# Will this change to a Trainium2 kernel pass its check?

The kernel runs 4 model parts in a row (falcon, t5enc, olmo, t5dec) on the 8 cores of one Trainium2 chip. It is written with Tile and Bass and kept as a source tree under src/, which a build step joins into one file. The check builds it, runs it in the instruction-level simulator with the race detector on, and compares the outputs with a reference. The source before the change passes.

## The change

~~~diff
--- a/src/common/plan.py
+++ b/src/common/plan.py
@@ -8,13 +8,14 @@
     ),
     "falcon.down": ((32, 201.875),),
     "t5enc.o": (
+        (8, 16),
         (28, 32), (56, 64), (84, 92),
         (139, 163),
         (192, 197),
         (201.875, TOP),
     ),
     "t5enc.g": (
-        (8, 16), (32, 56),
+        (32, 56),
         (64, 84), (163, 183),
         (183, 192), (197, 201.875),
     ),
--- a/src/olmo/attention.py
+++ b/src/olmo/attention.py
@@ -101,5 +101,5 @@
         ps = s.bank(banks[h], [P, P], F32, "mx")
         accumulate(nc, ps[:], ((s.v[r][:, h * E : (h + 1) * E], s.pts[i][h][:, r, :]) for r in range(i + 1)))
         affine(nc, engine, mt[:, h, :], ps[:])
-    s.ex.gather(f"mix{i}", s.mix_all[i][:].rearrange("p r h t -> p r (h t)"), flat(mt[:]), **BY_RANK)
+    s.ex.gather(f"mix{i}", s.mix_all[i].rearrange("p r h t -> p r (h t)"), flat(mt[:]), **BY_RANK)
 
--- a/src/olmo/ffn.py
+++ b/src/olmo/ffn.py
@@ -47,13 +47,13 @@
 def down_sum(s, ps, i, lo, ks):
     w = lambda k: s.wd[k // 2][:, k % 2, lo : lo + ps.shape[1]]
     pairs = [(s.hT[k][:, i * P : (i + 1) * P], w(k)) for k in ks]
-    accumulate(s.nc, ps[:], pairs, start=ks[0] == 0, stop=ks[-1] == FT - 1)
+    accumulate(s.nc, ps[:], pairs, start=0 in ks, stop=ks[-1] == FT - 1)
 def down_copy(s, ps, i, n, c=0):
     w = ps.shape[1]
     affine(s.nc, "dve" if (n + c) % 2 and i == 0 else "act", s.part[i][n][:, c * w : (c + 1) * w], ps[:])
 def down_late_last(s, i, ns, banks):
     ps = {n: s.bank(b, [P, 512], F32, "dn") for n, b in zip(ns, banks)}
-    for ks in (range(0, 4), range(4, 6), range(6, FT)):
+    for ks in ((4, 5, 0, 1), (2, 3), (6, 7)):
         for n in ns:
             down_sum(s, ps[n], i, n * 512, ks)
             if ks[-1] == FT - 1:
--- a/src/olmo/final.py
+++ b/src/olmo/final.py
@@ -1,4 +1,4 @@
-from src.common.base import ALU, F32, P, flat
+from src.common.base import ALU, F32, P
 from src.common.exchange import SPREAD
 from src.common.handover import Rows
 from src.common.norms import rsqrt_on_act, square_sum
@@ -30,7 +30,7 @@
     rsqrt_on_act(nc, st[:, 1:2], tot[:], D, EPS)
     v.scalar_tensor_tensor(out=out, in0=t, scalar=st[:, 1:2], in1=s.late[:, i, :], op0=ALU.mult, op1=ALU.add)
 def rows_for_all(s):
-    s.rows = Rows([flat(s.mix_all[0][:])], 1, D)
+    s.rows = Rows([s.rows_all], 1, D)
     s.ex.gather("rows0", s.rows[0], s.rows0[:], group="rows", **SPREAD)
 def store_rows_for_all(s):
     store_on_rank0(s, [(s.out[0:P, :], s.rows[0])])
--- a/src/olmo/kernel.py
+++ b/src/olmo/kernel.py
@@ -16,13 +16,14 @@
     DEPTH, State, down_loads, early_steps, gate_up_loads, landings, load_pool_library, load_wo, make_late_constants,
     spread_angles, spread_gains, tiles,
 )
+from src.t5enc.plan import spare_landings
 def make(program, before):
     s = State(program)
     take(s, before, "o")
     return s, early_steps(s, before)
 def queries_keys_values(s, before, tail):
     take_over(s, before, "g", (EARLY_HEAP, *HEAPS))
-    tiles(s, before.rows)
+    tiles(s, before.rows, spare_landings(before))
     s.ex.open(sets(tail.sets), landings(s, tail.landings))
     load_pool_library(s)
     s.nc.scalar.preload_act_table_set("natural_log_exp_and_others")
@@ -105,10 +106,10 @@
 def output_projection(s, tail):
     s.ys = []
     x_part(s, 0, range(4), (0, 1, 2, 3))
-    tail("D4 C3", *lent(s, 4, 5))
+    tail("D4", *lent(s, 4, 5))
     o_project(s, 0, (6, 7))
     o_project(s, 1, (4, 5))
-    tail("D5", *lent(s, 6, 7))
+    tail("C3 D5", *lent(s, 6, 7))
     x_part(s, 1, range(4), (4, 5, 6, 7))
     s.sent = s.ex.settle("y")
     tail("T4 T5 R3")
@@ -126,7 +127,7 @@
     for q, engine in enumerate(("act", "act", "dve", "dve")):
         y_part(s, 1, q, engine)
     tail("C4 C5 R4 R5")
-    s.stream.load(gate_up_loads(s, 4) + down_loads(s), after=s.sent, depth=DEPTH)
+    s.stream.load(gate_up_loads(s, 4) + down_loads(s, (0, 1, 3)), after=s.sent, depth=DEPTH)
     take(s, before, "d")
     early[0].act(None)
     s.x.own_rows(s, s.sbuf("xown", [P, NT, CW])[:], TOK)
--- a/src/olmo/oproj.py
+++ b/src/olmo/oproj.py
@@ -2,7 +2,7 @@
 from src.common.exchange import BY_RANK
 from src.common.norms import rsqrt_on_act, square_sum
 from src.common.psum import add_turned, affine
-from src.olmo.config import CW, D, EPS, H, KT, N_CORES, YC, YW
+from src.olmo.config import CW, D, EPS, H, KT, N_CORES, NT, YC, YW
 def o_project(s, i, banks):
     nc = s.nc
     ps = [s.bank(b, [P, P], F32, "y") for b in banks]
@@ -18,7 +18,8 @@
         d = slice((1 - c) * P, (2 - c) * P)
         nc.vector.tensor_tensor(out=yb[:, d], in0=ps[1 - c][:], in1=s.ga[:, d], op=ALU.mult)
     s.ys.append(ys)
-    s.ex.gather(f"y{i}", s.y_all[i][:], ys[:], group="y", **BY_RANK)
+    s.ex.broadcast(f"y{i}", s.y_all[i][:], ys[:], group="y", **BY_RANK)
+    s.ex.arrive(f"y{i}", hold=i == NT - 1)
 def x_part(s, i, qs, banks):
     for q, b in zip(qs, banks):
         ps = s.x2ps[i, q] = s.bank(b, [P, 4, P], F32, "x2")
--- a/src/olmo/plan.py
+++ b/src/olmo/plan.py
@@ -6,7 +6,7 @@
     **in_a_row(139, wg0=4096, wu0=4096, wg1=4096, wu1=4096, wg2=4096, wu2=4096),
     **in_a_row(64, wg3=4096, wu3=4096, wu4=4096, wg6=8192), "wg4": 84,
     **in_a_row(163, wg5=4096, wu5=4096, wu6=8192),
-    "wd0": 0, "wd1": 16, "wd2": 40, "wd3": 32,
+    "wd0": 0, "wd1": 16, "wd2": 8, "wd3": 32,
     **in_a_row(194, grow=1536, gm8=512, ang4=1024),
     **in_a_row(205.875, comb=544, sel4=32),
     **in_a_row(192, ones=256, rep8=256, zeros=256, junk=512),
@@ -15,7 +15,6 @@
     ),
     "late": 183,
     **in_a_row(197, part_all1_2=1024, part_all1_3=1024, gm=512, ysend0=544, ysend1=544, blk=512, fold=288),
-    "mix_all0": 8, "mix_all1": 12,
     **in_a_row(
         40, y_all0=4160, y_all1=4160, part_all0=4096, y_own0=544, y_own1=544,
         ssq_all=512, part_all1_0=1024, part_all1_1=1024,
--- a/src/olmo/tiles.py
+++ b/src/olmo/tiles.py
@@ -1,4 +1,4 @@
-from src.common.base import ALU, BF16, F32, P
+from src.common.base import ALU, BF16, F32, P, cut_in, flat
 from src.common.constants import ones_where
 from src.common.handover import Step, load_step
 from src.common.layer import Layer
@@ -35,15 +35,16 @@
     fold = s.sbuf("fold", [P, P + 8])
     g.memset(fold[:, :8], 0.0)
     ones_where(g, fold[:, 8:], [[-1, P]], 0, 8, range(0, P * N_CORES, P))
-def tiles(s, x):
+def tiles(s, x, mixed):
     s.x = x
     s.sbuf("ssq_all", [4 * N_CORES, P], F32)
-    s.mix_all = s.several("mix_all", NT, [P, N_CORES, H, P])
+    s.mix_all = [view.rearrange("p r (h t) -> p r h t", h=H) for view in mixed]
     s.y_all = s.several("y_all", NT, [P, N_CORES, YW], F32)
     s.y_own = s.several("y_own", NT, [P, YW], F32)
     s.sbuf("part_all0", [P, N_CORES, CW])
     s.part_all1 = s.several("part_all1_", 4, [P, 512])
-    s.out_all = s.mix_all[1][:].rearrange("p r h t -> p r (h t)")
+    s.rows_all, s.out_all = (flat(t[:]).bitcast(BF16)[:, 0:D] for t in s.y_all)
+    s.out_all = cut_in(s.out_all, N_CORES)
     s.sbuf("xT", [P, KT, T])
     s.sbuf("stat", [P, 4], F32)
     s.sbuf("rsc", [P, 4], F32)
@@ -57,15 +58,16 @@
         out=s.rsc[:, 0:1], in0=s.const.minus_half[:, 0:1], scalar1=1.0, scalar2=None, op0=ALU.mult
     )
 def landings(s, more):
-    shared = [s.ssq_all, *s.mix_all, *s.y_all, *s.y_own, s.part_all0, *s.part_all1]
+    shared = [s.ssq_all, *s.y_all, *s.y_own, s.part_all0, *s.part_all1]
     return [t[:] for t in shared] + more
 def early_steps(s, before):
-    s.w, s.wgu, s.wgu_tile = {}, {}, {}
+    s.w, s.wgu, s.wgu_tile, s.wd = {}, {}, {}, {}
     weights = [load_step(s, m, lambda m=m: attention_weights(s, m), 1.0, depth=DEPTH) for m in ("w_q", "w_k", "w_v")]
     return [
         *weights, load_step(s, "small", lambda: small_loads(s)), Step("constants", lambda _: make_constants(s)),
         load_step(s, "gate_up", lambda: gate_up_loads(s, 0), 2.0, depth=DEPTH),
         load_step(s, "gate_up_on", lambda: gate_up_loads(s, 1), 1.0, depth=DEPTH),
+        load_step(s, "down2", lambda: down_loads(s, (2,)), 1.0, depth=DEPTH),
     ]
 def small_loads(s):
     ins = s.ins
@@ -119,8 +121,8 @@
         for r in range(lo, hi):
             s.wgu[j, r], s.wgu_tile[j, r] = t[:, r - lo, :, :], t
     return loads
-def down_loads(s):
-    s.wd = s.several("wd", 4, [P, 2, D])
+def down_loads(s, qs):
+    s.wd |= {q: s.tile(f"wd{q}", [P, 2, D]) for q in qs}
     src = s.ins["w_down"].rearrange("(q p i) n -> p q (i n)", p=P, i=2)
-    return [Load(s.wd[q][:].rearrange("p i n -> p (i n)"), src[:, q, :], [s.wd[q][:]]) for q in range(4)]
+    return [Load(s.wd[q][:].rearrange("p i n -> p (i n)"), src[:, q, :], [s.wd[q][:]]) for q in qs]
 
--- a/src/t5dec/plan.py
+++ b/src/t5dec/plan.py
@@ -15,9 +15,9 @@
     "g_c_row": 179, "g_m_row": 179.5,
     **{f"memT{n}": at for n, at in enumerate((139, 143, 147, 151, 155, 159, 84, 88))},
     "hT": 16, "squares": 20,
-    "wco": 8,
-    "mix1_all": 116, "u1_all": 46, "mix2_all": 50, "u2_all": 26, "outg": 132, "rows1": 136, "rows2": 136.5,
-    "hid_all": 36,
+    "wco": 40,
+    "mix1_all": 116, "u1_all": 8, "mix2_all": 50, "u2_all": 26, "outg": 132, "rows1": 136, "rows2": 136.5,
+    "hid_all0": 12, "hid_all1": 14, "hid_all2": 36, "hid_all3": 38, "hid_all4": 54,
     "wg0": 92, "wu0": 97, "wg1": 102, "wu1": 56,
     "wg2": 163, "wu2": 168, "wg3": 173, "wu3": 178,
     **{f"wd{n}": at for n, at in enumerate((16, 18.5, 21, 23.5, 72, 74.5, 84, 86.5))},
@@ -26,7 +26,7 @@
     **{f"{name}{n}": 147 + 0.5 * (3 * n + i) for n in range(5) for i, name in enumerate(("gs", "gl", "us"))},
 })
 EARLY_HEAP = (32, 36)
-HEAPS = ((30, 32), (137, 139), (54, 56), (183, TOP))
+HEAPS = ((30, 32), (137, 139), (183, TOP))
 SETS = Block(
     ["mix1", "u1", "q1", *(f"mem{n}" for n in range(4)), "mix20", "mix21", "u20", "u21", "q2",
      *(f"h{n}" for n in range(5)), "out0", "out1", "near", "far"],
--- a/src/t5enc/plan.py
+++ b/src/t5enc/plan.py
@@ -58,6 +58,8 @@
     return e.block2("part", i - 1) if i < 4 else e.block3("part")
 def mix_view(e, i):
     return e.block("mix", i - 2) if i > 1 else e.mix01[:, i, :].rearrange("p (r f) -> p r f", r=8)
+def spare_landings(e):
+    return [e.block("part", 0), e.block2("part", 0)]
 def xy_view(e, i):
     return cut_in(e.xy[i][:], 8)
 def out_view(e, i):
@@ -80,6 +82,6 @@
     A8 M3 A9 N4 P10 P11 X1 M4 A10 A11 F0 N5 O2 O3 M5
 """
 FEED_FORWARD = """
-    F1 X2 F2 F3 X3 O4 O5 X4 F4 X5 G1 Z0 Z1 Z2 Z5 D0 T0 G2 C0 R0 Z3 D1 T1 G3 C1 R1 Z6 W0 D2 T2 G4 W1 Z4 G5
+    F1 X2 F2 F3 X3 O4 O5 X4 F4 X5 G1 Z0 Z1 Z2 Z5 D0 T0 G2 C0 R0 Z3 D1 T1 G3 C1 R1 Z6 W0 D2 T2 G4 W1 Z7 Z4 G5
 """
 
~~~

## Review

The diff moves olmo landings onto t5enc part blocks, splits t5dec hid_all, loads wd2 early and changes the y exchange from gather to broadcast plus arrive. Which files make up src/?

~~~text
$ wc -l src/*
     1 src/NAME
   206 src/build.py
   105 src/common/arena.py
    20 src/common/base.py
    36 src/common/constants.py
   117 src/common/exchange.py
    44 src/common/handover.py
    40 src/common/layer.py
    36 src/common/norms.py
    19 src/common/ordering.py
    30 src/common/plan.py
   155 src/common/planner.py
    58 src/common/psum.py
    54 src/common/routes.py
    32 src/common/sections.py
    21 src/common/softmax.py
    51 src/common/stream.py
   126 src/falcon/attention.py
    21 src/falcon/config.py
    56 src/falcon/kernel.py
   107 src/falcon/mlp.py
    69 src/falcon/oproj_ln2.py
    51 src/falcon/plan.py
   115 src/falcon/project.py
   110 src/falcon/start.py
    86 src/falcon/tokens.py
    36 src/main.py
   104 src/olmo/attention.py
    29 src/olmo/config.py
    60 src/olmo/ffn.py
    43 src/olmo/final.py
   191 src/olmo/kernel.py
    53 src/olmo/oproj.py
    32 src/olmo/plan.py
   125 src/olmo/tiles.py
    39 src/t5dec/config.py
   105 src/t5dec/cross.py
    46 src/t5dec/ffn.py
   137 src/t5dec/kernel.py
    49 src/t5dec/memory.py
    92 src/t5dec/plan.py
    40 src/t5dec/project.py
   112 src/t5dec/self_attention.py
    43 src/t5enc/attention.py
    28 src/t5enc/config.py
    77 src/t5enc/ffn.py
   134 src/t5enc/kernel.py
    84 src/t5enc/plan.py
    58 src/t5enc/project.py
    94 src/t5enc/tiles.py
    58 src/t5enc/wo.py
  3635 total
~~~

The listing shows 51 files, among them common/plan.py, common/planner.py, common/arena.py and one plan.py per layer. How does common/exchange.py implement gather, broadcast, arrive and hold?

~~~text
$ cat -n src/common/exchange.py | sed -n '1,80p'
1	from contextlib import ExitStack
2	from concourse import bass
3	from src.common.base import CORES, ENG, WHOLE_CHIP
4	from src.common.ordering import note_own_send, skip_own_sends, skip_triggers
5	from src.common.routes import address, arms
6	BY_RANK = dict(repeat="R p f -> S p R f")
7	ROWS = dict(repeat="R p f -> S (R p) f")
8	SPREAD = dict(repeat="R (i j) f -> S (R i) (j f)", sizes={"i": 16, "j": 8})
9	class Block:
10	    def __init__(self, sets, groups=(), like=()):
11	        self.sets, self.groups, self.like = list(sets), list(groups), dict(like)
12	        assert len(set(self.sets)) == len(self.sets) and set(self.like) <= set(self.sets)
13	        self.slots = len(self.sets) - len(self.like) + len(self.groups)
14	class Set:
15	    def __init__(self, slot):
16	        self.slot, self.triggers = slot, []
17	        self.forget()
18	    def expect(self, count, into, ranks=range(CORES)):
19	        for rank in ranks:
20	            self.owed[rank] += count
21	            self.into[rank].append(into)
22	    def forget(self):
23	        self.owed, self.into = dict.fromkeys(range(CORES), 0), {r: [] for r in range(CORES)}
24	class Group:
25	    def __init__(self, slot):
26	        self.slot, self.due, self.sources = slot, dict.fromkeys(range(CORES), 0), {r: [] for r in range(CORES)}
27	    def note(self, rank, source, count):
28	        self.due[rank] += count
29	        self.sources[rank].append(source)
30	class Exchange:
31	    def __init__(self, tc):
32	        self.tc, self.nc, self.cc, self._open = tc, tc.nc, None, None
33	    def open(self, block, landings):
34	        assert self._open is None, "the block before is still open"
35	        self._open, landings = ExitStack(), list(landings)
36	        self.cc = self._open.enter_context(
37	            self.tc.collective(replica_groups=WHOLE_CHIP, sems=block.slots, shared_outs=landings)
38	        )
39	        free, self._sets = iter(self.cc.sems), {}
40	        for name in block.sets:
41	            shared = name in block.like
42	            self._sets[name] = Set(self._sets[block.like[name]].slot if shared else next(free))
43	        self._groups = {name: Group(next(free)) for name in block.groups}
44	    def close(self):
45	        for name in self._groups:
46	            self.settle(name)
47	        owing = [name for name, one in self._sets.items() if any(one.owed.values())]
48	        assert not owing, f"nobody awaits {owing}"
49	        self._open.close()
50	        self._open = None
51	    def broadcast(self, name, dst, src, *, group=None, **pattern):
52	        one, group = self._sets[name], group and self._groups[group]
53	        one.expect(self.cc.remote_dma_broadcast_einops(
54	            dst, src, remote_sem=one.slot, local_sem=group.slot if group else None, **pattern
55	        ), dst)
56	        one.triggers.append(self.cc.last_trigger.ins)
57	        note_own_send(self.tc, self.cc.last_trigger.ins)
58	        if group:
59	            for rank in range(CORES):
60	                group.note(rank, src, self.nc.gpsimd.remote_dma_broadcast_local_sem_inc)
61	    def arrive(self, name, into=None, hold=False):
62	        one = self._sets[name]
63	        owed, landed = set(one.owed.values()), one.into[0]
64	        assert len(owed) == 1, f"{name} brings the cores different counts: {one.owed}"
65	        one.forget()
66	        return self.cc.wait_inc(one.slot, *owed, acquire=landed if into is None else into, block_collective=hold)
67	    def arrive_on(self, rank, *names):
68	        for one in (self._sets[name] for name in names):
69	            self.cc.wait_inc(one.slot, one.owed[rank], acquire=one.into[rank])
70	    def forget(self, *names):
71	        for name in names:
72	            self._sets[name].forget()
73	    def gather(self, name, dst, src, **how):
74	        self.broadcast(name, dst, src, **how)
75	        return self.arrive(name)
76	    def skip_own(self, name, inst):
77	        skip_triggers(self.tc, inst.ins, self._sets[name].triggers)
78	    def send(self, name, moves, *, group=None, then=None, apart=False):
79	        group, plans = group and self._groups[group], {rank: moves(rank) for rank in range(CORES)}
80	        set_of = lambda rank: self._sets[name(rank) if callable(name) else name]
~~~

exchange.py lines 51 to 75 show gather is broadcast followed by arrive with hold false; arrive passes hold as block_collective to wait_inc. How does olmo/kernel.py order output_projection and what follows it?

~~~text
$ cat -n src/olmo/kernel.py | sed -n '79,158p'
79	    scores(s, 0)
80	    open_scores(s, 1, (6, 0))
81	    scores(s, 1)
82	    row_max(s, 0, 0)
83	    row_max(s, 0, 1)
84	    exponents(s, 0, 0)
85	    exponents(s, 0, 1)
86	    row_max(s, 1, 0)
87	    project(s, s.vps[1], "w_v", 1, range(5, 11))
88	    s.keep_warm(1, 1)
89	    normalize(s, 0, 0)
90	    normalize(s, 0, 1)
91	    exponents(s, 1, 0)
92	    row_max(s, 1, 1)
93	    exponents(s, 1, 1)
94	    probs_T(s, 0, (4, 1))
95	    mix_heads(s, 0, (2, 3))
96	    project(s, s.vps[1], "w_v", 1, range(11, KT))
97	    s.nc.scalar.copy(s.v[1][:], s.vps[1][:])
98	    s.x2T = s.over("x2T", [P, KT, T], kib=0)
99	    s.keep_warm(1, 0)
100	    normalize(s, 1, 0)
101	    normalize(s, 1, 1)
102	    probs_T(s, 1, (4, 5))
103	    mix_heads(s, 1, (6, 7))
104	    make_late_constants(s)
105	def output_projection(s, tail):
106	    s.ys = []
107	    x_part(s, 0, range(4), (0, 1, 2, 3))
108	    tail("D4 C3", *lent(s, 4, 5))
109	    o_project(s, 0, (6, 7))
110	    o_project(s, 1, (4, 5))
111	    tail("D5", *lent(s, 6, 7))
112	    x_part(s, 1, range(4), (4, 5, 6, 7))
113	    s.sent = s.ex.settle("y")
114	    tail("T4 T5 R3")
115	def hidden(s, before, tail, early):
116	    take(s, before, "down")
117	    s.space.end_heap(*in_bytes(HEAPS[0])[0])
118	    s.space.more_heap(*in_bytes(LATE_HEAP))
119	    y_norm(s, 0)
120	    for q, engine in enumerate(("act", "act", "dve", "dve")):
121	        y_part(s, 0, q, engine)
122	    first, second = range(0, 4), range(4, 8)
123	    gate_up_open(s, first)
124	    gate_up(s, first, range(0, 6), slice(0, P))
125	    y_norm(s, 1)
126	    for q, engine in enumerate(("act", "act", "dve", "dve")):
127	        y_part(s, 1, q, engine)
128	    tail("C4 C5 R4 R5")
129	    s.stream.load(gate_up_loads(s, 4) + down_loads(s), after=s.sent, depth=DEPTH)
130	    take(s, before, "d")
131	    early[0].act(None)
132	    s.x.own_rows(s, s.sbuf("xown", [P, NT, CW])[:], TOK)
133	    gate_up(s, first, range(0, 6), slice(P, T))
134	    gate_up_open(s, second)
135	    gate_up(s, second, range(0, 6))
136	    gate_up(s, range(0, 8), range(6, 14))
137	    s.nc.scalar.preload_act_table_set("silu_and_others")
138	    finish_hidden(s, range(14, KT))
139	    for i in range(NT):
140	        s.ex.broadcast("part0", s.y_own[i][:], s.ys[i][:], group="parts", rearrange="R (S t) c -> S (t R) c")
141	def down_and_final(s, early, units, start):
142	    early[1].act(None)
143	    s.nc.scalar.preload_act_table_set("natural_log_exp_and_others")
144	    s.late = s.tile("late", [P, 4, CW], F32)
145	    s.part = [[s.over(f"part{i}_{n}", [P, 512], kib=12 + 4 * i + n) for n in range(4)] for i in range(NT)]
146	    s.sbuf("rows0", [P, CW])
147	    def send_part(n, name, cols=slice(0, 512)):
148	        into, rows = s.part_all1[n][:, cols], s.part[1][n][:, cols]
149	        s.ex.broadcast(name, into, rows, group="parts", rearrange="R (S t) f -> S (R t) f")
150	    s.own_ss = {}
151	    down_late_last(s, 0, (0, 1, 2), (0, 1, 2))
152	    for n in range(4):
153	        if n == 3:
154	            down(s, 0, n, (n,))
155	        for b in (2 * n, 2 * n + 1):
156	            cols = slice((b - 2 * n) * CW, (b - 2 * n + 1) * CW)
157	            rows = s.part[0][n][:, cols]
158	            s.ex.broadcast("part0", s.part_all0[b::8, :, :], rows, group="parts", rearrange="R (S t) c -> S t R c")
~~~

kernel.py line 129 loads the remaining weights after s.sent; part tiles at line 145 use over with kib 12 to 19. Where does t5enc/plan.py place part, mix, xy and the out views?

~~~text
$ cat -n src/t5enc/plan.py | sed -n '1,80p'
1	from src.common.arena import in_a_row, places, slots
2	from src.common.base import BF16, F32, P, cut_in
3	from src.common.exchange import Block
4	from src.t5enc.config import DC, KT_D, NT, N_NEXT, N_PB, N_PT, N_SN, SSQ_GROUPS, T
5	EARLY_HEAP, HEAP = (31, 32), (194, 201.875)
6	PLACES = places(dict(
7	    w_k=0, w_q=8, w_v=16, qt=28,
8	    w_d0=0, w_d1=16,
9	    xy=32,
10	    w_o=56, w_g=64, kt=84, xres=87, **in_a_row(90, mixq0=512, mixq1=512, mixt0=512, mixt1=512),
11	    mix01=92, hid=92,
12	    **in_a_row(92, res2=512, res3=512, res4=512, res5=512),
13	    block=100, block2=120, block3=132, scratch=139, w_u=163, bias=183, v=201.875,
14	    **in_a_row(
15	        183, gu0=512, gu1=512, gu2=512, gl0=256, gl1=256, gl2=256, rb2_0=512, rb2_1=512,
16	        outp0=512, outp1=512, sst0=512, sst1=512, res0=512, res1=512,
17	    ),
18	))
19	BLOCK, BLOCK2, BLOCK3, SCRATCH = 20 * 1024, 12 * 1024, 7 * 1024, 24 * 1024
20	IN_BLOCK = dict(
21	    mix=(slots(0, NT - 2, 4096), [8, 2 * P], BF16),
22	    xt=((0,), [KT_D // 2, T], BF16),
23	    pout=(slots(0, 2, 4096), [8, DC], BF16),
24	    half=((8192,), [4, DC], F32),
25	    part=((12288, 16384), [8, DC], BF16),
26	    rb=((12288,), [T], F32),
27	    xs=((16384,), [NT, DC], BF16),
28	)
29	IN_BLOCK2 = dict(
30	    xt=((0,), [KT_D // 2, T], BF16),
31	    part=(slots(0, 3, 4096), [8, DC], BF16),
32	)
33	IN_BLOCK3 = dict(
34	    part=((0,), [8, DC], BF16),
35	    xyraw=((4096,), [2, T], BF16),
36	)
37	_PB = N_SN * T * 4
38	_PT = _PB + N_PB * T * 2
39	IN_SCRATCH = dict(
40	    sn=(slots(0, N_SN, T * 4), [T], F32),
41	    pb=(slots(_PB, N_PB, T * 2), [NT, P], BF16),
42	    pt=(slots(_PT, N_PT, T * 2), [NT, P], BF16),
43	    junk=((_PT,), [8 * DC], BF16),
44	)
45	START_BANKS = (5, 6, 7, 0, 1, 2, 3, 4)
46	PT_BANKS, O_BANK, FREE_BANK, SCORE_BANKS = (0, 1), 2, 3, (4, 6)
47	HAND_OVER_BANKS = (4, 5, 6, 7, 3)
48	KINDS = dict(mix=NT, xy=NT, part=3, out=2, ssq=len(SSQ_GROUPS))
49	SETS = Block([(kind, i) for kind, n in KINDS.items() for i in range(n)])
50	TAIL_SETS = [(kind, i) for kind in ("part", "out") for i in range(KINDS[kind], NT)]
51	def landings(e):
52	    return in_blocks(e) + [t[:] for t in (e.mix01, *e.xy, *e.ssq)]
53	def in_blocks(e):
54	    return [e.xs[:, NT - 1, DC - 16 :], e.xt[1][:, 0, 0:16], e.xyraw[:, 0, 0:16]]
55	def part_view(e, i):
56	    if i in (0, NT - 1):
57	        return e.block("part", 1 if i == 0 else 0)
58	    return e.block2("part", i - 1) if i < 4 else e.block3("part")
59	def mix_view(e, i):
60	    return e.block("mix", i - 2) if i > 1 else e.mix01[:, i, :].rearrange("p (r f) -> p r f", r=8)
61	def xy_view(e, i):
62	    return cut_in(e.xy[i][:], 8)
63	def out_view(e, i):
64	    return xy_view(e, i) if i < N_NEXT else part_view(e, i - 2)
65	def ssq_group(i):
66	    return next(n for n, group in enumerate(SSQ_GROUPS) if i in group)
67	def ssq_view(e, i):
68	    n = ssq_group(i)
69	    view = e.ssq[n][:].rearrange("p (r k c) -> p r k c", r=8, c=32)
70	    return view[:, :, SSQ_GROUPS[n].index(i), :]
71	START = """
72	    T0 U0 B1 T1 U1 B1 K0 T2 R0 K1 E R1 U2 E T3 K2 R2 E U3 T4 K3 R3 U4 E T5 K4 R4 K5 E U5
73	    R5 E Q0 V0
74	"""
75	ATTENTION = """
76	    L0 S0 Q2 S1 Q1 P0 V5 S2 V1 P1 V4 S3 V3 P2 S4 V2 L1 P3 S5 A0 Q3 A1 N0 P4 M0 A2 P5 S6 Q4 S7 A3 N1
77	    Q5 P6 M1 S8 A4 Y0 P7 Y3 A5 S9 N2 O0 P8 A6 X0 S10 H1 A7 M2 N3 P9 S11 O1
78	"""
79	HAND_OVER = """
80	    A8 M3 A9 N4 P10 P11 X1 M4 A10 A11 F0 N5 O2 O3 M5
~~~

t5enc/plan.py lines 53 to 64 show block part 0 also serves part_view(5) and block2 part 0 serves part_view(1). Hazards: mix landings shared with tail parts; wd2 at 8 KiB; outputs in y_all. How does t5enc/ffn.py use part, out and tail steps?

~~~text
$ cat -n src/t5enc/ffn.py | sed -n '1,77p'
1	from src.common.base import ACTF, ALU, P, cut_in, flat
2	from src.common.exchange import BY_RANK
3	from src.common.psum import accumulate, add_turned, affine, product, times_row
4	from src.common.routes import rows_to_rank0, store_on_rank0
5	from src.common.sections import gated_tiles
6	from src.common.stream import cut
7	from src.t5enc.config import DC, NF, NT, N_NEXT
8	from src.t5enc.plan import out_view, part_view, ssq_group, xy_view
9	from src.t5enc.wo import ffn_columns
10	def ffn_up(e, i, j):
11	    nc, bank = e.nc, e.next_bank()
12	    gate_and_up(e, bank, i, j)
13	    n = NF * i + j
14	    gu, g = e.gu[n % 3], e.gl[n % 3]
15	    def activate():
16	        times_row(nc, cut_in(gu[:], 2), cut_in(bank[:, 0 : 2 * P], 2), e.rb2[i % 2][:])
17	        nc.scalar.activation(out=g[:], in_=gu[:, 0:P], func=ACTF.Gelu_apprx_tanh)
18	    def gate():
19	        nc.vector.tensor_tensor(hid_column(e, i, j), g[:], gu[:, P : 2 * P], ALU.mult)
20	    return activate, gate
21	def gate_and_up(e, bank, i, j):
22	    xy = xy_view(e, i).rearrange("p r (m t) -> p (r m) t", m=2)
23	    for half, w in ((0, e.w_g), (1, e.w_u)):
24	        last = product(e.nc, bank[:, half * P : (half + 1) * P], w[:, :, j * P : (j + 1) * P], xy)
25	    return last
26	def hid_column(e, i, j):
27	    return e.hid[i][:, j * P : (j + 1) * P]
28	def ffn_unit(e, i):
29	    nc, banks = e.nc, [e.next_bank() for _ in range(NF)]
30	    done = {
31	        ("sum", NF): [e.w_g, e.w_u, e.xy[i]],
32	        ("scale", NF): [*banks, e.rb2[i % 2]],
33	        ("gate", NF): [],
34	        ("product", NF): [*e.gu, *e.gl, e.hid[i]],
35	    }
36	    if i + 1 < NT:
37	        done["product", 3] = [e.ssq[ssq_group(i + 1)], e.sst[(i + 1) % 2]]
38	    gu, gl = lambda j: e.gu[j % 3], lambda j: e.gl[j % 3]
39	    with e.relay.section(done):
40	        gated_tiles(
41	            e.relay, nc, NF, 3,
42	            products=lambda j: gate_and_up(e, banks[j], i, j),
43	            scale=lambda j: times_row(nc, cut_in(gu(j)[:], 2), cut_in(banks[j][:, 0 : 2 * P], 2), e.rb2[i % 2][:]),
44	            activate=lambda j: nc.scalar.activation(out=gl(j)[:], in_=gu(j)[:, 0:P], func=ACTF.Gelu_apprx_tanh),
45	            multiply=lambda j: nc.vector.tensor_tensor(hid_column(e, i, j), gl(j)[:], gu(j)[:, P : 2 * P], ALU.mult),
46	            beside=lambda j: ffn_columns(e, i + 1) if j == 3 and i + 1 < NT else None,
47	        )
48	def down(e, i):
49	    nc, out, bank = e.nc, flat(e.block("pout", i)), e.next_bank()
50	    residual = [e.xyraw[:, m, i * P : (i + 1) * P] for m in range(2)]
51	    add_turned(nc, cut_in(bank[:, 0:DC], 2), residual, e.const.ident[:], True, True)
52	    e.res[i] = e.tile(f"res{i}", [P, DC])
53	    affine(nc, "act", e.res[i][:], bank[:, 0:DC])
54	    for n in range(4):
55	        bank, cols = e.next_bank(), slice(512 * n, 512 * n + 512)
56	        pairs = ((hid_column(e, i, k), e.w_d[k][:, cols]) for k in range(NF))
57	        e.last_matmul = accumulate(nc, bank[:], pairs)
58	        affine(nc, "dve" if n == 3 else "act", out[:, cols], bank[:])
59	def send_partials(e, i):
60	    e.ex.broadcast(("part", i), part_view(e, i), e.block("pout", i), rearrange="R p S f -> S p R f")
61	    e.ex.arrive(("part", i))
62	def combine(e, i):
63	    part, half = part_view(e, i), e.block("half")
64	    add = lambda out, a, b: e.nc.vector.tensor_tensor(out, a, b, ALU.add)
65	    e.arrived = add(half, part[:, 0:4, :], part[:, 4:8, :])
66	    add(half[:, 0:2, :], half[:, 0:2, :], half[:, 2:4, :])
67	    add(half[:, 0, :], half[:, 0, :], half[:, 1, :])
68	    add(own_rows(e, i), half[:, 0, :], e.res[i][:])
69	def own_rows(e, i):
70	    return e.outp[i % 2][:] if i < N_NEXT else out_view(e, i)[:, 0, :]
71	def send_out(e, i):
72	    if i < N_NEXT:
73	        e.ex.gather(("out", i), out_view(e, i), own_rows(e, i), **BY_RANK)
74	    else:
75	        rows_to_rank0(e.ex, ("out", i), own_rows(e, i), lambda r: out_view(e, i)[:, r, :])
76	def store_out(e, i):
77	    store_on_rank0(e, cut(e.out[i * P : (i + 1) * P, :], flat(out_view(e, i)), 1024))
~~~

ffn.py lines 60 to 76 show part, half, own rows and out landings: tile 5 lands in block part 0, tile 3 sends its output through part_view(1). Which lines in src touch the olmo landings, hid_all, u1_all, wco, wd2's holder and the early list?

~~~text
$ grep -rnE 'mix_all|y_all|out_all|rows_all|hid_all|u1_all|wco|s\.wd|early\[|last_rows|HEAPS' src
src/main.py:34:    t5dec.self_attention(d, c, lambda: olmo.last_rows(c))
src/t5dec/plan.py:18:    "wco": 8,
src/t5dec/plan.py:19:    "mix1_all": 116, "u1_all": 46, "mix2_all": 50, "u2_all": 26, "outg": 132, "rows1": 136, "rows2": 136.5,
src/t5dec/plan.py:20:    "hid_all": 36,
src/t5dec/plan.py:29:HEAPS = ((30, 32), (137, 139), (54, 56), (183, TOP))
src/t5dec/ffn.py:30:def down_matmuls(st, n, ps, hid_all):
src/t5dec/ffn.py:37:        st.sums(ps[h][:], [(hid_all[:, s, :], w)], start=n == 0 and s == 0, stop=n == 4 and s == 7)
src/t5dec/kernel.py:13:from src.t5dec.plan import EARLY_HEAP, HEAPS, SETS, State, by_core, down, early_steps, ffn
src/t5dec/kernel.py:31:    for name in ("mix1_all", "u1_all"):
src/t5dec/kernel.py:35:    st.hid_all = st.several("hid_all", 5, [P, N_CORES, T])
src/t5dec/kernel.py:39:    st.arriving = [*(st.t[n] for n in ("mix1_all", "u1_all", "rows1", "rows2")), *st.mix2_all, *st.u2_all, *st.hid_all]
src/t5dec/kernel.py:52:def self_attention(st, before, last_rows):
src/t5dec/kernel.py:53:    take_over(st, before, "rows", HEAPS, banks=((2, 4), (5, 8)))
src/t5dec/kernel.py:60:    st.ex.open(SETS, [*(t[:] for t in landings), before.out_all])
src/t5dec/kernel.py:71:    last_rows()
src/t5dec/kernel.py:77:            gather_direct(st, "u1", u[:], st.t["u1_all"], "gathered")
src/t5dec/kernel.py:82:    loads = ffn(st, 0) + ffn(st, 1) + by_core(st, "wco") + ffn(st, 2) + ffn(st, 3) + down(st, DOWN_AHEAD)
src/t5dec/kernel.py:92:    cross_attention(st, slots(st.t["u1_all"][:]), st.t["rows1"], lambda order: memory_units(st, order), send)
src/t5dec/kernel.py:97:    x2, sq2 = project_residual(st, "co", "wco", halves, st.x1, st.x1g, st.t["g_m"], (2, 4), send_u2)
src/t5dec/kernel.py:119:        gather_direct(st, f"h{n}", hid[:], st.hid_all[n], "gathered")
src/t5dec/kernel.py:122:        down_matmuls(st, n, dps, st.hid_all[n])
src/t5dec/kernel.py:124:    seen += [*st.arriving[1:], st.t["wcv"], st.t["wco"]]
src/olmo/final.py:33:    s.rows = Rows([flat(s.mix_all[0][:])], 1, D)
src/olmo/final.py:38:    rows_to_rank0(s.ex, "near", s.out_all[:, 0, :], lambda r: s.out_all[:, r, :], far="far")
src/olmo/final.py:42:        return out, s.out_all[:, lo : lo + n, :]
src/olmo/plan.py:18:    "mix_all0": 8, "mix_all1": 12,
src/olmo/plan.py:20:        40, y_all0=4160, y_all1=4160, part_all0=4096, y_own0=544, y_own1=544,
src/olmo/plan.py:26:EARLY_HEAP, HEAPS, LATE_HEAP = (76, 84), ((188, 192), (193.25, 194)), (24, 28)
src/olmo/attention.py:104:    s.ex.gather(f"mix{i}", s.mix_all[i][:].rearrange("p r h t -> p r (h t)"), flat(mt[:]), **BY_RANK)
src/olmo/ffn.py:48:    w = lambda k: s.wd[k // 2][:, k % 2, lo : lo + ps.shape[1]]
src/olmo/oproj.py:12:            nc.tensor.matmul(ps[c][:], s.mix_all[i][:, k // H, k % H, :], w, start=k == 0, stop=k == KT - 1)
src/olmo/oproj.py:21:    s.ex.gather(f"y{i}", s.y_all[i][:], ys[:], group="y", **BY_RANK)
src/olmo/oproj.py:29:    ya = s.y_all[i]
src/olmo/tiles.py:41:    s.mix_all = s.several("mix_all", NT, [P, N_CORES, H, P])
src/olmo/tiles.py:42:    s.y_all = s.several("y_all", NT, [P, N_CORES, YW], F32)
src/olmo/tiles.py:46:    s.out_all = s.mix_all[1][:].rearrange("p r h t -> p r (h t)")
src/olmo/tiles.py:60:    shared = [s.ssq_all, *s.mix_all, *s.y_all, *s.y_own, s.part_all0, *s.part_all1]
src/olmo/tiles.py:123:    s.wd = s.several("wd", 4, [P, 2, D])
src/olmo/tiles.py:125:    return [Load(s.wd[q][:].rearrange("p i n -> p (i n)"), src[:, q, :], [s.wd[q][:]]) for q in range(4)]
src/olmo/kernel.py:14:from src.olmo.plan import EARLY_HEAP, HEAPS, LATE_HEAP, sets
(49 lines in all)
~~~

The grep shows hid_all built by several at t5dec/kernel.py line 35, the open at line 60 with before.out_all, last_rows at line 71, and wco loading at line 82. In what order do they run against olmo's last reads?

~~~text
$ cat -n src/t5dec/kernel.py | sed -n '17,96p'
17	    self_softmax, self_v, x_scales, x_squares, x_transposed,
18	)
19	def make(program, before):
20	    st = State(program)
21	    return st, early_steps(st, before)
22	def early_units(st, before, order):
23	    if not st.lent:
24	        st.lent = True
25	        take_banks(st, before, (0, 2), (4, 5))
26	    memory_units(st, order)
27	def _tiles(st):
28	    sb = st.sb
29	    for n in range(OWN_TILES, RT):
30	        memory_tile(st, n)
31	    for name in ("mix1_all", "u1_all"):
32	        sb(name, [P, N_CORES, 2, T])
33	    st.mix2_all = st.several("mix2_all", 2, [P, N_CORES, 2, HALF])
34	    st.u2_all = st.several("u2_all", 2, [P, N_CORES, T])
35	    st.hid_all = st.several("hid_all", 5, [P, N_CORES, T])
36	    for name in ("rows1", "rows2"):
37	        sb(name, [N_CORES, T], F32)
38	    sb("outg", [P, N_CORES, C])
39	    st.arriving = [*(st.t[n] for n in ("mix1_all", "u1_all", "rows1", "rows2")), *st.mix2_all, *st.u2_all, *st.hid_all]
40	    sb("v", [P, RT, C])
41	    st.nc.vector.memset(sb("onesf", [P, P], F32)[:], 1.0)
42	def slots(t):
43	    return t.rearrange("p r m t -> p (r m) t")
44	def start(st, before):
45	    take(st, before, "down")
46	    st.space.heap(*in_bytes(EARLY_HEAP))
47	    st.t["x"] = before.rows[0]
48	    gains(st, "g_a", [P, KD], "o (p k) -> o k p", 0)
49	    idle(st.nc, st.bank(1, [P, 4, P], name="warm")[:], st.const.ident, WARM_X)
50	    x_squares(st)
51	    x_transposed(st, (4, 1))
52	def self_attention(st, before, last_rows):
53	    take_over(st, before, "rows", HEAPS, banks=((2, 4), (5, 8)))
54	    st.use_banks((6, 7), (1, 0), dve=5)
55	    _tiles(st)
56	    pick_x_columns(st)
57	    self_qk(st, "qsT", "wq", 2, act_copy(st))
58	    x_scales(st, 5)
59	    landings = [*st.arriving, *(st.t[f"memT{n}"] for n in range(OWN_TILES, RT)), st.t["outg"]]
60	    st.ex.open(SETS, [*(t[:] for t in landings), before.out_all])
61	    self_qk(st, "ksT", "wk", 3, dve_scaled(st))
62	    memory_units(st, UNITS_A[0])
63	    scores = self_scores(st)
64	    prob, sums = self_softmax(st, scores)
65	    self_v(st, 0)
66	    memory_units(st, UNITS_A[1])
67	    pT, rq = self_probT(st, prob, sums)
68	    memory_units(st, UNITS_A[2])
69	    mix1 = self_mix(st, pT, rq)
70	    gather_direct(st, "mix1", mix1[:], st.t["mix1_all"], "mix1")
71	    last_rows()
72	    memory_units(st, UNITS_B)
73	    share_tiles(st, range(OWN_TILES))
74	    st.ex.settle("mix1")
75	    def send_u1(m, u):
76	        if m == 1:
77	            gather_direct(st, "u1", u[:], st.t["u1_all"], "gathered")
78	    x0, g_c, g_m = st.t["xsT"], st.t["g_c"], st.t["g_m"]
79	    x0g = gained(st, "x0g", x0, g_c)
80	    mixed = [(slice(0, T), slots(st.t["mix1_all"][:]))]
81	    st.x1, sq1 = project_residual(st, "o", "wo", mixed, x0, x0g, g_c, (2, 3), send_u1)
82	    loads = ffn(st, 0) + ffn(st, 1) + by_core(st, "wco") + ffn(st, 2) + ffn(st, 3) + down(st, DOWN_AHEAD)
83	    st.stream.load(loads, after=st.projected["o"], fine=FINE)
84	    memory_units(st, UNITS_C[0])
85	    st.ex.gather("q1", st.t["rows1"][:], square_sums(st, "o", sq1, 4)[:], **ROWS)
86	    st.x1g = gained(st, "x1g", st.x1, g_m)
87	    memory_units(st, UNITS_C[1])
88	    st.ex.settle("mem")
89	def cross(st):
90	    def send(a, mix2):
91	        gather_direct(st, f"mix2{a}", mix2[:], st.mix2_all[a], "gathered")
92	    cross_attention(st, slots(st.t["u1_all"][:]), st.t["rows1"], lambda order: memory_units(st, order), send)
93	    st.keep_warm(WARM_MIX2, 3)
94	    def send_u2(m, u):
95	        gather_direct(st, f"u2{m}", u[:, m, :], st.u2_all[m], "gathered")
96	    halves = [(half(a), slots(st.mix2_all[a][:])) for a in range(2)]
~~~

self_attention takes olmo's rows span, opens with before.out_all, calls last_rows at line 71, lists wco among the loads at line 82 and issues them at line 83. What do final.py's rows and last output steps read and send, and when is out_all stored?

~~~text
$ cat -n src/olmo/final.py | sed -n '1,43p'
1	from src.common.base import ALU, F32, P, flat
2	from src.common.exchange import SPREAD
3	from src.common.handover import Rows
4	from src.common.norms import rsqrt_on_act, square_sum
5	from src.common.psum import accumulate, affine
6	from src.common.routes import rows_to_rank0, store_on_rank0
7	from src.olmo.config import CW, D, EPS, N_CORES, TOK
8	def gain_rows(s, bank):
9	    nc = s.nc
10	    ps = s.bank(bank, [P, CW], F32, "gm")
11	    nc.tensor.matmul(ps[:], s.rep8[:], s.gm8[:], start=True, stop=True)
12	    affine(nc, "act", s.sbuf("gm", [P, CW])[:], ps[:])
13	def sum_partials(s, bank):
14	    ps = s.bank(bank, [P, CW], F32, "sums")
15	    accumulate(s.nc, ps[:], ((s.const.ident[:], s.part_all0[:, r, :]) for r in range(N_CORES)))
16	    return ps[:]
17	def fold(s, ps, n):
18	    for b in (2 * n, 2 * n + 1):
19	        rows = s.part_all1[n][:, (b - 2 * n) * CW : (b - 2 * n + 1) * CW]
20	        s.nc.tensor.matmul(ps[:], s.fold[:, 8 - b : 8 - b + P], rows, start=b == 0, stop=b == 7)
21	def square_rows(s, y, i):
22	    st = s.fs[i] = s.tile(f"fs{i}", [P, 2], F32)
23	    square_sum(s.nc, s.tile("junk", [P, CW])[:], y, st[:, 0:1])
24	    s.nc.vector.tensor_tensor(out=s.late[:, 2 + i, :], in0=y, in1=s.gm[:], op=ALU.mult)
25	def norm_and_add(s, i, bank, out):
26	    nc, v = s.nc, s.nc.vector
27	    st, t = s.fs[i], s.late[:, 2 + i, :]
28	    tot = s.bank(bank, [P, 1], F32, "ft")
29	    nc.tensor.matmul(tot[:], s.blk[:], st[:, 0:1], start=True, stop=True)
30	    rsqrt_on_act(nc, st[:, 1:2], tot[:], D, EPS)
31	    v.scalar_tensor_tensor(out=out, in0=t, scalar=st[:, 1:2], in1=s.late[:, i, :], op0=ALU.mult, op1=ALU.add)
32	def rows_for_all(s):
33	    s.rows = Rows([flat(s.mix_all[0][:])], 1, D)
34	    s.ex.gather("rows0", s.rows[0], s.rows0[:], group="rows", **SPREAD)
35	def store_rows_for_all(s):
36	    store_on_rank0(s, [(s.out[0:P, :], s.rows[0])])
37	def rows_for_rank0(s):
38	    rows_to_rank0(s.ex, "near", s.out_all[:, 0, :], lambda r: s.out_all[:, r, :], far="far")
39	    def store(lo, n):
40	        at = P + lo * TOK
41	        out = s.out[at : at + n * TOK, :].rearrange("(r t) (b c) -> (t b) r c", t=TOK, b=8)
42	        return out, s.out_all[:, lo : lo + n, :]
43	    store_on_rank0(s, [store(*part) for part in ((0, 1), (1, 3), (4, 4))])
~~~

final.py lines 32 to 43, before the change, gather rows0 into mix_all[0] and send out_all to rank 0, and store_on_rank0 stores from both; the diff makes both bitcast slices of y_all. Where does lib define block_collective?

~~~text
$ grep -rnE 'block_collective|shared_outs' lib/concourse
(library or docs, not printed)
~~~

The listing pointed to lib/concourse/tile.py lines 607 to 806 for block_collective, and to lines 981 and 1077 for checks of tensor names in shared_outs. Does a wait with block_collective execute on Pool and hold later sends?

~~~text
$ cat -n lib/concourse/tile.py | sed -n '736,812p'
(library or docs, not printed)
~~~

tile.py lines 745 to 773 show a blocking wait executes on Pool and keeps this collective's later sends behind it, so T5 and R3 follow the y1 arrival. Which mix and y landings do o_project, x_part and y_part in olmo/oproj.py read?

~~~text
$ cat -n src/olmo/oproj.py | sed -n '1,53p'
1	from src.common.base import ALU, AX, BF16, F32, P
2	from src.common.exchange import BY_RANK
3	from src.common.norms import rsqrt_on_act, square_sum
4	from src.common.psum import add_turned, affine
5	from src.olmo.config import CW, D, EPS, H, KT, N_CORES, YC, YW
6	def o_project(s, i, banks):
7	    nc = s.nc
8	    ps = [s.bank(b, [P, P], F32, "y") for b in banks]
9	    for k in range(KT):
10	        for c in range(2):
11	            w = s.wo[:, k, c * P : (c + 1) * P]
12	            nc.tensor.matmul(ps[c][:], s.mix_all[i][:, k // H, k % H, :], w, start=k == 0, stop=k == KT - 1)
13	    ys = s.sbuf(f"ysend{i}", [P, YW], F32)
14	    yb = ys[:, 0:YC].bitcast(BF16)
15	    junk = s.tile("junk", [P, P])
16	    for c in range(2):
17	        square_sum(nc, junk[:], ps[c][:], ys[:, YC + c : YC + c + 1])
18	        d = slice((1 - c) * P, (2 - c) * P)
19	        nc.vector.tensor_tensor(out=yb[:, d], in0=ps[1 - c][:], in1=s.ga[:, d], op=ALU.mult)
20	    s.ys.append(ys)
21	    s.ex.gather(f"y{i}", s.y_all[i][:], ys[:], group="y", **BY_RANK)
22	def x_part(s, i, qs, banks):
23	    for q, b in zip(qs, banks):
24	        ps = s.x2ps[i, q] = s.bank(b, [P, 4, P], F32, "x2")
25	        blocks = [s.x[i][:, r * CW + h : (r + 1) * CW : 2] for r in (2 * q, 2 * q + 1) for h in range(2)]
26	        add_turned(s.nc, ps, blocks, s.const.ident[:], True, False)
27	def y_norm(s, i):
28	    v = s.nc.vector
29	    ya = s.y_all[i]
30	    st = s.tile(f"n2_{i}", [P, 2], F32)
31	    first = v.tensor_reduce(out=st[:, 0:1], in_=ya[:, :, YC:YW], axis=AX.XY, op=ALU.add)
32	    rsqrt_on_act(s.nc, st[:, 1:2], st[:, 0:1], D, EPS)
33	    yn = s.yn[i] = s.over(f"yn{i}", [P, N_CORES, CW], kib=12 + 4 * i)
34	    for q in range(4):
35	        rr = slice(2 * q, 2 * q + 2)
36	        affine(s.nc, "dve", yn[:, rr, :], ya[:, rr, 0:YC].bitcast(BF16), st[:, 1:2])
37	    return first
38	def y_part(s, i, q, engine):
39	    ps = s.x2ps[i, q]
40	    blocks = [s.yn[i][:, r, h:CW:2] for r in (2 * q, 2 * q + 1) for h in range(2)]
41	    add_turned(s.nc, ps, blocks, s.const.ident[:], False, True)
42	    affine(s.nc, engine, s.x2T[:, 4 * q : 4 * q + 4, i * P : (i + 1) * P], ps[:])
43	def own_sums(s, i, bank):
44	    ps = s.own_ss[i] = s.bank(bank, [P, 1], F32, "oss")
45	    for c in range(YC, YW):
46	        s.nc.tensor.matmul(ps[:], s.blk[:], s.y_own[i][:, c : c + 1], start=c == YC, stop=c == YW - 1)
47	def own_rows(s, i):
48	    yo = s.y_own[i]
49	    ss = s.tile(f"oss{i}", [P, 1], F32)
50	    rsqrt_on_act(s.nc, ss[:], s.own_ss[i][:], D, EPS)
51	    s.nc.vector.scalar_tensor_tensor(
52	        out=s.late[:, i, :], in0=yo[:, 0:YC].bitcast(BF16), scalar=ss[:], in1=s.xown[:, i, :], op0=ALU.mult, op1=ALU.add
53	    )
~~~

oproj.py shows y_norm reads y_all on DVE. How does accumulate set start and stop of the accumulation groups, which code drops dependencies, and does any of it touch mix, y, part or rows?

~~~text
$ grep -rnE 'skip_own|skip_triggers|declare_no_dep|unordered_writes|apart=True|arrived|def accumulate|start=start' src
src/common/routes.py:33:    ex.send(name, moves, group=group, apart=True)
src/common/psum.py:2:def accumulate(nc, out, pairs, start=True, stop=True, each=None, **how):
src/common/psum.py:5:        last = nc.tensor.matmul(out, lhsT, rhs, start=start and n == 0, stop=stop and n == len(pairs) - 1, **how)
src/common/psum.py:22:        how = dict(start=start and n == 0, stop=stop, skip_group_check=True)
src/common/exchange.py:4:from src.common.ordering import note_own_send, skip_own_sends, skip_triggers
src/common/exchange.py:76:    def skip_own(self, name, inst):
src/common/exchange.py:77:        skip_triggers(self.tc, inst.ins, self._sets[name].triggers)
src/common/exchange.py:98:                    skip_own_sends(self.tc, sent.ins, "it shares no bytes with the broadcasts before it")
src/common/planner.py:149:            def pe(out=out, pairs=pairs, start=start, stop=stop):
src/common/planner.py:151:                return accumulate(self.nc, out(t), pairs(), start=start, stop=stop)
src/common/ordering.py:6:def unordered_writes(tc, inst, writer):
src/common/ordering.py:7:    tc.declare_no_dep(inst, writer, reason="scratch that is never read")
src/common/ordering.py:10:def skip_own_sends(tc, inst, reason="the wait for the arrival covers the core's own broadcast"):
src/common/ordering.py:11:    tc.declare_no_dep(inst, group=OWN_SENDS, reason=reason)
src/common/ordering.py:12:def skip_triggers(tc, inst, triggers):
src/common/ordering.py:14:        tc.declare_no_dep(
src/t5dec/plan.py:6:from src.common.ordering import skip_own_sends
src/t5dec/plan.py:48:        return accumulate(self.nc, out, pairs, each=lambda inst: skip_own_sends(self.tc, inst.ins), **how)
src/t5dec/plan.py:50:        return product(self.nc, out, w, x, ks, each=lambda inst: skip_own_sends(self.tc, inst.ins), **how)
src/t5dec/memory.py:21:        swap(st.ex, f"mem{n}", 1, own, other, ALL_ENGINES, "mem", apart=True)
src/t5dec/kernel.py:105:    arrived = ffn_matmuls(st, 0, u2_all, even)
src/t5dec/kernel.py:106:    st.stream.load(down(st, DOWN_BEHIND), after=arrived, fine=FINE)
src/olmo/ffn.py:21:        s.gu[m][:, j, cols], w, s.x2T[:, k, cols], start=start, stop=k == KT - 1, skip_group_check=True
src/falcon/mlp.py:25:def plan_up(k, s, arrived, after):
src/falcon/mlp.py:37:        deps = [*arrived, *k.ready_up[q]]
src/falcon/attention.py:2:from src.common.ordering import unordered_writes
src/falcon/attention.py:47:                        unordered_writes(k.tc, one.ins, writer)
src/falcon/oproj_ln2.py:36:def plan_o_proj(k, s, arrived):
src/falcon/oproj_ln2.py:42:    pieces = [(lambda t: t[:], pairs(i), [arrived, k.ready_w_o[i]], i == 0, i == 7, prio) for i in range(8)]
src/falcon/oproj_ln2.py:50:def plan_ln2(k, s, arrived):
src/falcon/oproj_ln2.py:54:    ag = op("aggr", {"dve": (0.27, lambda: nc.vector.bn_aggr(mv[:], k.st2[s][:]))}, [arrived])
src/t5enc/ffn.py:65:    e.arrived = add(half, part[:, 0:4, :], part[:, 4:8, :])
~~~

The grep shows PE reads skipping own broadcasts in t5dec, and skip_own defined with no caller printed in olmo. The heap sum and the tensor name after bitcast stay open. Does the changed kernel pass the check?

## Verdict

1. The mixes move into t5enc block part 0 and block2 part 0, wd2 to 8 KiB and early, rows and out_all into y_all, and dec landings elsewhere.
2. T5 lands in block part 0 and R3 in block2 part 0 (t5enc/plan.py 55-64). A peer's y1 depends on its o_project 1 (oproj.py 6-21). The executed y1 wait holds this collective's later sends until its count is reached (tile.py 745-750), and T4 T5 R3 follow it. C3 writes mix_all1 and now follows o_project 1, its reader.
3. mix1 after part(1): C1 feeds the gathered out(1) before olmo opens (FEED_FORWARD in the diff, ffn.py 62-73).
4. rows0 and out_all over y_all: y_norm reads feed y_part, x2T and the partials; rows0 sums all eight (final.py 13-16). near and far follow a new open with out_all (t5dec/kernel.py 60).
5. u1_all at 8, hid_all0 at 12 and hid_all1 at 14 replace wd2; all are landings of that open.
6. down_late_last starts at k 4 and stops at k 7; psum.py line 5 starts only the first pair.
7. wco over rows and out_all overlapped mix_all0 and mix_all1 before; whether its load waits for the out_all send's source was not read and stays open.
8. Open: the t5dec heap sum without (54, 56), likely under the remaining 27.5 KiB, and bitcast landings keeping their tensor name, likely. The y1 hold weighs most and holds.

Forecast: passes.

## The check

~~~text
tile_stack_falcon_t5_olmo_t5dec.py: 49 modules, 3485 lines
Relative error of output 0 in the simulator: 4.741e-03
Relative error of output 1 in the simulator: 6.382e-03
Relative error of output 2 in the simulator: 7.222e-03
Relative error of output 3 in the simulator: 8.189e-03
1 passed
~~~

## What the pass rests on

The changed kernel passed, with errors between 4.741e-03 and 8.189e-03. The bitcast landings and the t5dec heap did not fail the build; the wco order is settled only as far as that pass shows. Does the kernel fail when the executed y1 wait becomes a marker that executes nothing itself?

The executed y1 wait on Pool keeps T5 and R3 behind the y1 arrival from every core. A peer's y1 follows that peer's o_project reads of its mix landings, so the wait orders a remote write of part 5 into block part 0, and of out 3 into block2 part 0 on core 0, after those reads. Without hold the marker executes nothing, settle("y") waits for the core's own sends, and nothing read orders the peer's matmul reads before the remote writes. The race detector should report a data race.

~~~diff
--- a/src/olmo/oproj.py
+++ b/src/olmo/oproj.py
@@ -19,7 +19,7 @@
         nc.vector.tensor_tensor(out=yb[:, d], in0=ps[1 - c][:], in1=s.ga[:, d], op=ALU.mult)
     s.ys.append(ys)
     s.ex.broadcast(f"y{i}", s.y_all[i][:], ys[:], group="y", **BY_RANK)
-    s.ex.arrive(f"y{i}", hold=i == NT - 1)
+    s.ex.arrive(f"y{i}")
 def x_part(s, i, qs, banks):
     for q, b in zip(qs, banks):
         ps = s.x2ps[i, q] = s.bank(b, [P, 4, P], F32, "x2")
~~~

The build should succeed and the run should end in a RaceCondition between a remote write of part 5 or out 3 and an o_project matmul read of the block or block2 tile on another core.

~~~text
tile_stack_falcon_t5_olmo_t5dec.py: 49 modules, 3485 lines
E   concourse.bass_interp.WorkerRaceCondition: Worker process crashed during simulation: 1 (exit code 1), 3 (exit code 1), 4 (exit code 1), 5 (exit code 1), 6 (exit code 1), 7 (exit code 1), 8 (exit code 1)
E   Worker 1 raised bass_rust.RaceCondition: Multi-core race on block_13842: prior op issued by core 0, current op issued by core 5 (detected on core 0)
E   WRITE(block_13842) without proper synchronization with prior op READ(block_13842) which is core 0 PE instruction #8665, but this WRITE is only synchronized with core 0 PE instructions through #8546.
E   Prior Instruction I-31934 :  PE Ldweights in=[dt.bfloat16@block_13842_set+7424:[[10240, 128], [1, 128]]] tile_size=(128, 128) tile_position=(0, 0)  layer=timed_kernel
E   Current Instruction I-18112 :  PL RemoteDMABroadcastHostgenTriggerAnt wait:S[Activation_88]>=310 out=[dt.bfloat16@block_13842_set+6144:[[10240, 128], [1, 2048]]] in=[dt.bfloat16@block_13842_set+2048:[[10240, 128], [1, 2048]]] contiguous_bytes=512 remote_sem=118 remote_sem_name=collective_1_88 local_sem_update=SyncUpdate(sync_type='semaphore', id=176, ant_name='DMAHOSTGEN3_88', update_mode='sem-add-imm', update_value=16, update_reg=None) src_stride_d=512 src_stride_i=262144 src_stride_j=0 dst_stride_s=512 dst_stride_i=262144 dst_stride_j=0 dim_i=128 dim_j=1 dst_shared=False cce=0 cce_dtype=0 replica_group_size=8 port_peer_only=False  layer=timed_kernel
E   Prior READ AP: PhysicalAccessPattern(ap=[[10240, 128], [1, 128]], offset=7424, dtype=dt.bfloat16, dynamic_ap_info=None, memref='block_13842', memsetref='block_13842_set', shape_register=None, bass_ap=None)
E   Current WRITE AP: PhysicalAccessPattern(ap=[[10240, 128], [1, 256]], offset=7424, dtype=dt.bfloat16, dynamic_ap_info=None, memref='block_13842', memsetref='block_13842_set', shape_register=None, bass_ap=None)
E   Shadow view of prior READ:811
E   Shadow view of current WRITE:2206
E   Prior Instruction Traceback:
E     File "test_sim_stack_falcon_t5_olmo_t5dec.py", line 1161, in test_tile_stack_falcon_t5_olmo_t5dec
E       _rtest()
E     File "test_sim_stack_falcon_t5_olmo_t5dec.py", line 867, in test_tile_stack_falcon_t5_olmo_t5dec
E       _ret = tile_stack_falcon_t5_olmo_t5dec_kernel(tc, ins, outs)
E     File "src/main.py:18, in tile_stack_falcon_t5_olmo_t5dec_kernel
E       run(common_layer__Program(tc, ins, outs, sbuf, psum))
E     File "src/main.py:30, in run
E       olmo_kernel__output_projection(c, tail)
E     File "src/olmo/kernel.py:110, in olmo_kernel__output_projection
E       olmo_oproj__o_project(s, 0, (6, 7))
E     File "src/olmo/oproj.py:12, in olmo_oproj__o_project
E       nc.tensor.matmul(ps[c][:], s.mix_all[i][:, k // olmo_config__H, k % olmo_config__H, :], w, start=k == 0, stop=k == olmo_config__KT - 1)
E   Current Instruction Traceback:
E     File "test_sim_stack_falcon_t5_olmo_t5dec.py", line 1161, in test_tile_stack_falcon_t5_olmo_t5dec
E       _rtest()
E     File "test_sim_stack_falcon_t5_olmo_t5dec.py", line 867, in test_tile_stack_falcon_t5_olmo_t5dec
E       _ret = tile_stack_falcon_t5_olmo_t5dec_kernel(tc, ins, outs)
E     File "src/main.py:18, in tile_stack_falcon_t5_olmo_t5dec_kernel
E       run(common_layer__Program(tc, ins, outs, sbuf, psum))
E     File "src/main.py:30, in run
E       olmo_kernel__output_projection(c, tail)
E     File "src/olmo/kernel.py:115, in olmo_kernel__output_projection
E       tail("T4 T5 R3")
E     File "src/t5enc/kernel.py:61, in __call__
E       common_ordering__run_script(script, self.steps)
E     File "src/common/ordering.py:19, in common_ordering__run_script
E       steps[word[0]](*([int(word[1:])] if word[1:] else []))
E     File "src/t5enc/kernel.py:130, in <lambda>
E       "T": lambda i: t5enc_ffn__send_partials(e, i),
E     File "src/t5enc/ffn.py:60, in t5enc_ffn__send_partials
...
E       trigger = self.tc.nc.gpsimd.remote_dma_broadcast_einops(
E     File "concourse/bass.py", line 830, in remote_dma_broadcast_einops
E   (The other workers' errors are in this exception's `raised`, and on stderr.)
1 failed
~~~

## Why

In the changed kernel mix_all[0] is t5enc's block part 0, where T5 later lands part 5 (src/t5enc/plan.py, part_view). With hold, the y1 wait in src/olmo/oproj.py executes on Pool, and the same collective's later sends are not issued before its count is reached (lib/concourse/tile.py, wait_inc). T5 comes later on that collective; each core sends y0, then y1, filled from its o_project 0 and 1. Without hold, the run ended in a RaceCondition: core 5's T5 broadcast wrote block on core 0, unsynchronized with a PE read of o_project 0. The runs do not isolate R3, C3's new place, wd2 or the moved t5dec landings.

In these runs, a mix landing shared with part 5 held with the executed y1 wait and raced with the marker; the source before passed with the marker and separate mix landings.

Read before the verdict: src/common/exchange.py:1-80, src/olmo/kernel.py:79-158, src/t5enc/plan.py:1-80, src/t5enc/ffn.py:1-77, src/t5dec/kernel.py:17-96, src/olmo/final.py:1-43, lib/concourse/tile.py:736-812, src/olmo/oproj.py:1-53.
